# Will this change to a Trainium2 kernel pass its check?

The kernel runs 3 model parts in a row (commandr, nemotron, minicpmd) on the 8 cores of one Trainium2 chip. It is written with Tile and Bass and kept as a source tree under src/, which a build step joins into one file. The check builds it, runs it in the instruction-level simulator with the race detector on, and compares the outputs with a reference. The source before the change passes.

## The change

~~~diff
--- a/src/commandr/layer.py
+++ b/src/commandr/layer.py
@@ -65,7 +65,7 @@
         return exchange.fold_aside(k, y, k.arena.get("c.fold", [P, x.shape[1]], F32)[:], recv, x)
     ps = exchange.fold(k, bank, recv, [x])
     k.nc.scalar.copy(out=y, in_=ps[:])
-def hand_over(k, b, x_next, norm, filler):
+def hand_over(k, b, x_next, norm, filler, flip):
     pipe = gemm.Pipe(k, "c_out")
     pieces = [out.piece(k, b, pipe, j, (1, 2, 3)) for j in range(NEXT_OWN)]
     filler.add(out.piece(k, b, pipe, NEXT_OWN, (4, 5)))
@@ -107,6 +107,7 @@
         r.gather_rows(everyone, mine)
         add_up(k, b, 2, late)
         filler.fill(2)
+        flip()
     k.stream.release(everyone[0:1, 0:16])
 def last_buffers(b):
     i = NEXT_OWN % 2
--- a/src/commandr/plan.py
+++ b/src/commandr/plan.py
@@ -12,7 +12,7 @@
         ],
     ),
     **pack(LOW, [("c.hT", KT * TOKENS * 2, "start", "c.ffn")]),
-    **pack(LOW, [(f"c.{name}{i}", CORES * TOKENS * 2, "c.out0", "c.sum") for i in range(2) for name in ("part", "recv")]),
+    **pack(LOW, [(f"c.{name}{i}", CORES * TOKENS * 2, "c.out0", ("c.out0", "c.sum")[i]) for i in range(2) for name in ("part", "recv")]),
     **pack(
         LOW + 24,
         [
--- a/src/commandr/write.py
+++ b/src/commandr/write.py
@@ -1,20 +1,21 @@
 from src.commandr.config import D, OWN, TOKENS, TT
 from src.common import root, transpose
 from src.common.hw import BF, CORES, P
-def flips(k, b, banks):
-    b.ynat = k.arena.get("c.ynat", [P, TT, OWN, P], BF)
-    jobs = []
-    for tt in range(TT):
-        box = []
-        def start(tt=tt, box=box):
-            src = [b.yT[:, j, tt * P : (tt + 1) * P] for j in range(OWN)]
-            box.append(transpose.blocks(k, "yflip", banks[tt % len(banks)], src, P))
-        jobs.append((0.4, start, lambda tt=tt, box=box: k.nc.scalar.copy(out=b.ynat[:, tt, :, :], in_=box[0][:])))
-    return jobs
-def send(k, b):
-    b.full = k.nc.dram_tensor("c_full", [TOKENS, D], BF)
-    places = b.full[:, :].rearrange("(t p) (j r d) -> p t j r d", p=P, r=CORES, d=P)
-    root.send(k, b.full, lambda r: places[:, :, :, r, :], b.ynat[:])
-def save(k, b, out):
-    k.nc.sync.dma_start(out=out[:, :], in_=b.full[:, :], cond=k.root)
+class Part:
+    def __init__(self, k, b, first, end):
+        self.k, self.b, self.tiles = k, b, range(first, end)
+        self.cols = slice(first * D // OWN, end * D // OWN)
+        self.nat = k.arena.get("c.ynat", [P, TT, len(self.tiles), P], BF, part=TT * first * P * 2)
+    def flip(self, banks):
+        for tt in range(TT):
+            src = [self.b.yT[:, j, tt * P : (tt + 1) * P] for j in self.tiles]
+            ps = transpose.blocks(self.k, "yflip", banks[tt % len(banks)], src, P)
+            self.k.nc.scalar.copy(out=self.nat[:, tt, :, :], in_=ps[:])
+    def send(self):
+        n = (self.cols.stop - self.cols.start)
+        self.full = self.k.nc.dram_tensor(f"c_full{self.tiles[0]}", [TOKENS, n], BF)
+        places = self.full[:, :].rearrange("(t p) (j r d) -> p t j r d", p=P, r=CORES, d=P)
+        root.send(self.k, self.full, lambda r: places[:, :, :, r, :], self.nat[:])
+    def save(self, out):
+        self.k.nc.sync.dma_start(out=out[:, self.cols], in_=self.full[:, :], cond=self.k.root)
 
--- a/src/common/stream.py
+++ b/src/common/stream.py
@@ -1,6 +1,6 @@
 from src.common.hw import BF, F32, P, width
 class Load:
-    def __init__(self, name, shape, source=None, parts=None, begin=None, aside=False):
+    def __init__(self, name, shape, source=None, parts=None, begin=None, aside=None):
         self.name, self.shape = name, shape
         self.aside = aside
         self.parts = parts or [(lambda tile: tile[:], source)]
@@ -16,7 +16,7 @@
     def __init__(self, k, base, size):
         self.k, self.base, self.size = k, base, size
         self.queue = []
-        self.aside = []
+        self.aside = {}
         self.live = {}
         self.sems = {e: [k.tc.alloc_semaphore(f"load_{e}{i}") for i in range(n)] for e, n in LANES.items()}
         self.ration = None
@@ -43,12 +43,12 @@
         self.pump()
     def open_aside(self, name):
         at, size, _, _ = self.k.arena.plan[name]
-        self.aside.append((at - self.base, at - self.base + size))
+        self.aside[name] = (at - self.base, at - self.base + size)
     def room(self, load, nbytes):
-        for i, (at, end) in enumerate(self.aside if load.aside else ()):
-            if at + nbytes <= end:
-                self.aside[i] = (at + nbytes, end)
-                return at
+        at, end = self.aside.get(load.aside, (0, 0))
+        if at + nbytes <= end:
+            self.aside[load.aside] = (at + nbytes, end)
+            return at
         gaps, at = [], 0
         for first, end in sorted((first, end) for first, end, _ in self.live.values() if first >= 0) + [(self.size, 0)]:
             gaps.append((first - at, at))
--- a/src/minicpmd/ffn.py
+++ b/src/minicpmd/ffn.py
@@ -1,23 +1,26 @@
 from src.common import gated, gemm
 from src.common.hw import BF, F32, P
 from src.minicpmd.config import B, FF, FT, KT, LAST
-from src.minicpmd.loads import BLOCKS
+from src.minicpmd.loads import FFN_STEP
 def prepare(k, b):
     b.hid = k.arena.get("m.hid", [P, FT, B], BF)
     k.nc.gpsimd.memset(b.hid[0:LAST, FT - 1, :], 0.0)
 def weight(k, part, t, m):
     at = min(m * P, FF - P)
-    c = next(c for c, cols in BLOCKS if c <= at < c + cols)
-    half = KT // 2
-    return k.stream[f"m.{part}.{c}.{t // half * half}"][:, t % half, at - c : at - c + P]
+    return k.stream[f"m.{part}.{t // FFN_STEP * FFN_STEP}"][:, t % FFN_STEP, at : at + P]
 def hidden(k, b, h, banks):
     nc = k.nc
     both = []
     for part, bank in zip(("gate", "up"), banks):
         ps = k.arena.bank("m" + part, [P, FT, B], F32, bank)
-        for m in range(FT):
-            gemm.accumulate(k, ps[:, m, :], [(weight(k, part, t, m), h[:, t, :]) for t in range(KT)])
-        k.stream.free(*(f"m.{part}.{c}.{i}" for c, _ in BLOCKS for i in (0, KT // 2)))
+        for t in range(KT):
+            for m in range(FT):
+                nc.tensor.matmul(
+                    ps[:, m, :], lhsT=weight(k, part, t, m), rhs=h[:, t, :],
+                    start=t + m == 0, stop=t == KT - 1 and m == FT - 1, skip_group_check=True,
+                )
+            if (t + 1) % FFN_STEP == 0:
+                k.stream.free(f"m.{part}.{t + 1 - FFN_STEP}")
         both.append(ps)
     gate, up = both
     t = k.arena.get("m.gate", [P, FT, B], F32)
--- a/src/minicpmd/loads.py
+++ b/src/minicpmd/loads.py
@@ -2,17 +2,18 @@
 from src.common.stream import Load, in_runs, rows_by_tile
 from src.minicpmd.config import D, FF, FT, HC, KT, LAT, LT, NOPE, OK, OT, QD, ROPE, ST
 STEP = KT // 10
-BLOCKS = [(0, 256), (256, 256), (512, 288)]
+FFN_STEP = 2
+ASIDE = {("up", 14): "aside2", ("up", 16): "aside3", ("up", 18): "aside3"}
 Q_COLS, KV_COLS = HC * QD, LAT + ROPE
 def queries(k):
     w_q, w_kv = k.ins["minicpmd_w_q"], k.ins["minicpmd_w_kv"]
-    res = [Load("m.uk", [P, LT, HC * NOPE], k.ins["minicpmd_w_uk"].rearrange("(c p) h e -> p c (h e)", p=P), aside=True)]
+    res = [Load("m.uk", [P, LT, HC * NOPE], k.ins["minicpmd_w_uk"].rearrange("(c p) h e -> p c (h e)", p=P), aside="aside1")]
     split = STEP * Q_COLS
     wide = lambda ap: ap.rearrange("p (k m) -> p k m", k=STEP)
     for i in range(0, KT, STEP):
         q, kv = (rows_by_tile(w, i, i + STEP) for w in (w_q, w_kv))
         parts = [(lambda t: wide(t[:, 0:split]), q), (lambda t: wide(t[:, split:]), kv)]
-        res.append(Load(f"m.qkv.{i}", [P, STEP * (Q_COLS + KV_COLS)], parts=parts, aside=True))
+        res.append(Load(f"m.qkv.{i}", [P, STEP * (Q_COLS + KV_COLS)], parts=parts, aside="aside1"))
     return res
 def q_weights(k, t, head):
     at = t % STEP * Q_COLS + head * QD
@@ -33,10 +34,9 @@
 def ffn(k):
     res = []
     for part in ("gate", "up"):
-        for c, cols in BLOCKS:
-            src = k.ins[f"minicpmd_w_{part}"][:, c : c + cols]
-            aside = part == "up" and c == BLOCKS[-1][0]
-            res += [Load(f"m.{part}.{c}.{i}", [P, KT // 2, cols], rows_by_tile(src, i, i + KT // 2), aside=aside) for i in (0, KT // 2)]
+        for i in range(0, KT, FFN_STEP):
+            src = rows_by_tile(k.ins[f"minicpmd_w_{part}"], i, i + FFN_STEP)
+            res.append(Load(f"m.{part}.{i}", [P, FFN_STEP, FF], src, aside=ASIDE.get((part, i))))
     w = k.ins["minicpmd_w_down"]
     for m in range(FT):
         first = min(m * P, FF - P)
--- a/src/nemotron/layer.py
+++ b/src/nemotron/layer.py
@@ -29,7 +29,7 @@
     b.own0 = k.arena.get("n.own0", [P, OWN * TOKENS], BF)
     mine = bass.ds(k.vector_pid * (OWN * TOKENS), OWN * TOKENS)
     k.nc.vector.tensor_copy(out=b.own0[:], in_=x.rearrange("p t n -> p (t n)")[:, mine])
-def attend(k, b, opened):
+def attend(k, b, half, opened):
     get = k.arena.get
     b.qraw = get("n.qraw", [P, HEADS, TOKENS], BF)
     b.kraw = get("n.kraw", [P, TOKENS], BF)
@@ -45,7 +45,7 @@
     soft = get("n.soft", [P, 2, 2, HEADS], F32)
     b.soft = soft[:].rearrange("p u a h -> p u a h")
     b.mixT = get("n.mixT", [P, HEADS, TOKENS], BF)
-    qkv.project(k, b, (0, 1, 2))
+    qkv.project(k, b, (0, 1, 2), half)
     r = opened()
     qkv.rotate(k, b, (3, 6, 7))
     qkv.turn_values(k, b, 2)
@@ -80,7 +80,7 @@
     r.gather_rows(everyone, mine)
     r.close()
     last()
-    k.stream.open_aside("aside")
+    k.stream.open_aside("aside1")
     k.stream.release(everyone[0:1, 0:16])
 def feed(k, b):
     get = k.arena.get
@@ -103,6 +103,6 @@
     k.nc.vector.tensor_tensor(out=b.next[:], in0=ps[:].rearrange("p (j t) -> p j t", t=NEXT), in1=b.own1[:, :, 0:NEXT], op=ALU.add)
     r.gather(x_next, b.next[:].rearrange("p j t -> p (j t)"))
     r.close()
-    fill(3)
+    fill(9)
     k.nc.gpsimd.tensor_copy(out=b.yT[:, :, 0:NEXT], in_=b.next[:])
 
--- a/src/nemotron/loads.py
+++ b/src/nemotron/loads.py
@@ -1,24 +1,21 @@
 from src.common.hw import P
 from src.common.stream import Load, rows_by_tile
 from src.nemotron.config import D, HEADS, KT, OWN, UP, UT
-UP_COLS = 3 * P
+UP_STEP = 2
 OUT_COLS = 384
 def qkv(k):
     res = []
     for part, cols in (("q", HEADS * P), ("k", P), ("v", P)):
         for i in range(0, KT, KT // 2):
-            res.append(Load(f"n.{part}.{i}", [P, KT // 2, cols], rows_by_tile(k.ins[f"nemotron_w_{part}"], i, i + KT // 2)))
+            src = rows_by_tile(k.ins[f"nemotron_w_{part}"], i, i + KT // 2)
+            res.append(Load(f"n.{part}.{i}", [P, KT // 2, cols], src, aside=None if part == "q" else "aside0"))
     return res
 def proj(k):
     w = k.ins["nemotron_w_o"]
     return [Load(f"n.o.{i}", [P, KT // 2, OWN * P], rows_by_tile(w, i, i + KT // 2)) for i in range(0, KT, KT // 2)]
 def up(k):
     w = k.ins["nemotron_w_up"]
-    res = []
-    for i in range(0, KT, KT // 2):
-        for c in range(0, UP, UP_COLS):
-            res.append(Load(f"n.up.{c}.{i}", [P, KT // 2, UP_COLS], rows_by_tile(w[:, c : c + UP_COLS], i, i + KT // 2)))
-    return res
+    return [Load(f"n.up.{i}", [P, UP_STEP, UP], rows_by_tile(w, i, i + UP_STEP)) for i in range(0, KT, UP_STEP)]
 def down(k):
     w = k.ins["nemotron_w_down"]
     return [Load(f"n.down.{c}", [P, UT, OUT_COLS], rows_by_tile(w[:, c : c + OUT_COLS], 0, UT)) for c in range(0, D, OUT_COLS)]
--- a/src/nemotron/mlp.py
+++ b/src/nemotron/mlp.py
@@ -1,10 +1,9 @@
 from src.common import gemm
 from src.common.hw import ACT, ALU, CORES, F32, P
-from src.nemotron.config import GROUPS, HEADS, KT, LATE, NEXT, OWN, TOKENS, UP, UT
-from src.nemotron.loads import OUT_COLS, UP_COLS
+from src.nemotron.config import GROUPS, HEADS, KT, LATE, NEXT, OWN, TOKENS, UT
+from src.nemotron.loads import OUT_COLS, UP_STEP
 def up(k, b, banks):
     nc = k.nc
-    half = KT // 2
     sums, early, late, hid, hid2 = (k.tc.alloc_semaphore(f"n_{s}") for s in ("sums", "early", "late", "hid", "hid2"))
     two = [slice(m, min(m + 2, UT)) for m in range(0, UT, 2)]
     tiles = [k.arena.bank("nup", [P, ms.stop - ms.start, TOKENS], F32, bank) for ms, bank in zip(two, banks)]
@@ -14,10 +13,9 @@
             h, place = b.h[kt]
             for ms, ps in zip(two, tiles):
                 for i, m in enumerate(range(ms.start, ms.stop)):
-                    c, o = m * P // UP_COLS, m * P % UP_COLS
                     last = kt == KT - 1 and m == ms.stop - 1
                     res = nc.tensor.matmul(
-                        ps[:, i, :], lhsT=w[c][:, kt % half, o : o + P], rhs=h[:, place, :],
+                        ps[:, i, :], lhsT=w[kt // UP_STEP][:, kt % UP_STEP, m * P : (m + 1) * P], rhs=h[:, place, :],
                         start=kt == 0 and i == 0, stop=last, skip_group_check=True,
                     )
         res.then_inc(sums, 1)
@@ -35,18 +33,16 @@
         square(b.hidB).then_inc(hid2, 1)
     for first, after in GROUPS:
         kts = range(first, after)
-        names = [f"n.up.{c}.{first // half * half}" for c in range(0, UP, UP_COLS)]
-        w = [k.stream[name] for name in names]
+        w = {step: k.stream[f"n.up.{step * UP_STEP}"] for step in {kt // UP_STEP: 0 for kt in kts}}
         end = kts[-1] == KT - 1
-        done = {(sums, 1): [b.h[first][0][:]] + [x[:] for x in w] + ([] if end else whole)}
+        done = {(sums, 1): [b.h[first][0][:]] + [x[:] for x in w.values()] + ([] if end else whole)}
         if end:
             done |= {(early, len(two)): [], (late, len(two)): whole, (hid, 1): [b.hidA[:]], (hid2, 1): [b.hidB[:]]}
         with k.tc.tile_critical(name="up", done=done):
             multiply(kts, w)
             if end:
                 activate()
-        if kts[-1] % half == half - 1:
-            k.stream.free(*names)
+        k.stream.free(*(f"n.up.{kt - UP_STEP + 1}" for kt in kts if (kt + 1) % UP_STEP == 0))
 def operands(k, name, tile, moving):
     c, o = tile * P // OUT_COLS * OUT_COLS, tile * P % OUT_COLS
     w = k.stream[f"n.{name}.{c}"]
--- a/src/nemotron/plan.py
+++ b/src/nemotron/plan.py
@@ -29,9 +29,10 @@
             ("n.rtmp", 2 * TOKENS * 4, "c.out1", "n.attn"),
         ],
     ),
-    **pack(LOW, [("n.x1", WIDE, "n.qkv", "n.norm2")]),
-    **pack(LOW + 9, [("aside", 24 * KB, "n.norm2", "m.q")]),
-    **pack(LOW + 33, [("n.h", WIDE, "n.norm1", "n.qkv")]),
+    **pack(LOW, [("n.x1", WIDE, "n.attn", "n.norm2")]),
+    **pack(LOW + 9, [("aside1", 24 * KB, "n.norm2", "m.q")]),
+    **pack(LOW, [("n.h", WIDE, "n.norm1", "n.qkv")]),
+    **pack(LOW + 33, [("aside0", 9 * KB, "c.out0", "n.qkv")]),
     **pack(LOW + 33, [("n.h2", WIDE, "n.norm2", "n.up")]),
     **pack(LOW + 33, [("n.partB", KT * LATE * 2, "n.down", "n.sum")]),
     **pack(LOW + 54, [("n.own0", ROWS * 2, "c.out0", "n.proj")]),
--- a/src/nemotron/qkv.py
+++ b/src/nemotron/qkv.py
@@ -4,7 +4,7 @@
 HALF = KT // 2
 def weight(k, part, kt, cols):
     return k.stream[f"n.{part}.{kt // HALF * HALF}"][:, kt % HALF, cols]
-def project(k, b, banks):
+def project(k, b, banks, middle):
     nc = k.nc
     low = k.arena.bank("nq", [P, 2, TOKENS], F32, banks[0])
     high = k.arena.bank("nqk", [P, 2, TOKENS], F32, banks[1])
@@ -19,6 +19,8 @@
         if kt % HALF == HALF - 1:
             k.stream.free(*(f"n.{part}.{kt // HALF * HALF}" for part in "qkv"))
             k.stream.hold()
+        if kt == HALF - 1:
+            middle()
     nc.vector.tensor_copy(out=b.kraw[:], in_=high[:, 0, :])
     nc.scalar.copy(out=b.vraw[:], in_=val[:])
     nc.vector.tensor_copy(out=b.qraw[:, 2, :], in_=high[:, 1, :])
--- a/src/schedule.py
+++ b/src/schedule.py
@@ -1,6 +1,8 @@
 from contextlib import ExitStack
 from src import setup
 from src.commandr import layer as commandr
+from src.commandr.config import NEXT_OWN
+from src.commandr.config import OWN as C_OWN
 from src.commandr import write as c_write
 from src.common import norms
 from src.common.hw import BF, CORES, P
@@ -22,12 +24,15 @@
         minicpmd.turn_constants(k, m, 7)
     commandr.project(k, c, constants)
     commandr.feed(k, c)
+    k.stream.open_aside("aside0")
     norms.tables(k)
     n.x0 = k.arena.get("n.x0", [P, OWN, CORES, TOKENS], BF)
     norm = nemotron.column_norm(k, 0)
-    commandr.hand_over(k, c, n.x0, norm, k.filler)
+    c.parts = [c_write.Part(k, c, first, end) for first, end in ((0, NEXT_OWN), (NEXT_OWN, C_OWN))]
+    commandr.hand_over(k, c, n.x0, norm, k.filler, lambda: c.parts[0].flip((3, 2, 1)))
     return norm
 def second_layer(k, c, n, m, norm):
+    c.parts[0].send()
     x = n.x0[:].rearrange("p j r t -> p (j r) t")
     nemotron.normalize(k, n, x, norm, "a", 1)
     nemotron.take_own(k, n, x)
@@ -37,9 +42,9 @@
         r.scatter(recv, part)
     def turn_first_output():
         commandr.add_up(k, c, 3, commandr.ALL, 6)
-        run_jobs(c_write.flips(k, c, (3, 4)))
+        c.parts[1].flip((3, 4, 7))
     norm = nemotron.column_norm(k, 5)
-    r = nemotron.attend(k, n, lambda: nemotron.open_middle(k, n, norm, recv))
+    r = nemotron.attend(k, n, lambda: c.parts[0].save(k.outs[0]), lambda: nemotron.open_middle(k, n, norm, recv))
     nemotron.middle(k, n, r, norm, last_tiles, turn_first_output)
     m.x = k.arena.get("m.x", [P, CORES, OWN * NEXT], BF)
     r = nemotron.open_hand_over(k, n, m.x[:])
@@ -55,11 +60,11 @@
         if s == 0:
             k.filler.drain()
             n_write.scatter(k, n)
-            c_write.send(k, c)
+            c.parts[1].send()
             k.stream.open_aside("aside2")
             k.stream.open_aside("aside3")
         if s == SEQ - 1:
-            c_write.save(k, c, k.outs[0])
+            c.parts[1].save(k.outs[0])
         if s < SEQ:
             run_jobs(cache.flips(k, m, s, (6, 7)))
     def turn_second_output():
~~~

## Review

The diff turns the aside list of src/common/stream.py into a dictionary keyed by region name, and loads now name their region. Starting from that hunk: how do room, open_aside and pump place a load, and what guards the bytes of an aside region against the tile that lay there before?

~~~text
$ cat -n src/common/stream.py | sed -n '1,80p'
1	from src.common.hw import BF, F32, P, width
2	class Load:
3	    def __init__(self, name, shape, source=None, parts=None, begin=None, aside=False):
4	        self.name, self.shape = name, shape
5	        self.aside = aside
6	        self.parts = parts or [(lambda tile: tile[:], source)]
7	        self.begin = begin
8	    @property
9	    def bytes(self):
10	        n = width(BF)
11	        for s in self.shape[1:]:
12	            n *= s
13	        return n
14	LANES = {"sync": 16, "scalar": 3, "gpsimd": 6}
15	class Stream:
16	    def __init__(self, k, base, size):
17	        self.k, self.base, self.size = k, base, size
18	        self.queue = []
19	        self.aside = []
20	        self.live = {}
21	        self.sems = {e: [k.tc.alloc_semaphore(f"load_{e}{i}") for i in range(n)] for e, n in LANES.items()}
22	        self.ration = None
23	        self.gates = {t: k.arena.get(f"k.gate{width(t)}", [1, 16], t) for t in (BF, F32)}
24	    def start(self, tile, parts, engine):
25	        sems = self.sems[engine]
26	        sem = sems.pop(0)
27	        sems.append(sem)
28	        with self.k.tc.tile_critical(name="load", done={(sem, 16 * len(parts)): [tile[:]]}):
29	            for out, source in parts:
30	                getattr(self.k.nc, engine).dma_start(out=out, in_=source).then_inc(sem, 16)
31	    def push(self, loads):
32	        self.queue += loads
33	        self.pump()
34	    def free(self, *names):
35	        for name in names:
36	            del self.live[name]
37	        self.pump()
38	    def hold(self):
39	        self.ration = 0
40	    def release(self, arrival, ration=None):
41	        self.ration = ration
42	        self.k.nc.sync.dma_start(out=self.gates[arrival.dtype][:], in_=arrival)
43	        self.pump()
44	    def open_aside(self, name):
45	        at, size, _, _ = self.k.arena.plan[name]
46	        self.aside.append((at - self.base, at - self.base + size))
47	    def room(self, load, nbytes):
48	        for i, (at, end) in enumerate(self.aside if load.aside else ()):
49	            if at + nbytes <= end:
50	                self.aside[i] = (at + nbytes, end)
51	                return at
52	        gaps, at = [], 0
53	        for first, end in sorted((first, end) for first, end, _ in self.live.values() if first >= 0) + [(self.size, 0)]:
54	            gaps.append((first - at, at))
55	            at = end
56	        return min((gap for gap in gaps if gap[0] >= nbytes), default=(0, None))[1]
57	    def pump(self):
58	        while self.queue and self.ration != 0:
59	            load = self.queue[0]
60	            nbytes = -(-load.bytes // 32) * 32
61	            at = self.room(load, nbytes)
62	            if at is None:
63	                return
64	            self.queue.pop(0)
65	            if self.ration:
66	                self.ration -= 1
67	            tile = self.k.arena.at(load.name, load.shape, BF, self.base + at)
68	            self.live[load.name] = (at, at + nbytes, tile)
69	            if load.begin:
70	                load.begin(tile)
71	                continue
72	            self.start(tile, [(store(tile), source) for store, source in load.parts], "sync")
73	    def __getitem__(self, name):
74	        assert name in self.live, f"{name} is not loaded; the ring holds {sorted(self.live)}"
75	        return self.live[name][2]
76	RUN = 512
77	def in_runs(source):
78	    n = source.shape[1]
79	    cut = lambda x, i: x[:, i : min(n, i + RUN)]
80	    return [(lambda tile, i=i: cut(tile, i), cut(source, i)) for i in range(0, n, RUN)]
~~~

Room takes bytes from the region without asking whether they are free, and lanes are reused in rotation over 16 sync semaphores. From the src/schedule.py hunks: in which order do the open_aside calls and the two output parts run?

~~~text
$ cat -n src/schedule.py | sed -n '1,80p'
1	from contextlib import ExitStack
2	from src import setup
3	from src.commandr import layer as commandr
4	from src.commandr import write as c_write
5	from src.common import norms
6	from src.common.hw import BF, CORES, P
7	from src.minicpmd import cache
8	from src.minicpmd import layer as minicpmd
9	from src.minicpmd import queries
10	from src.minicpmd.config import SEQ
11	from src.nemotron import layer as nemotron
12	from src.nemotron import mlp as n_mlp
13	from src.nemotron import write as n_write
14	from src.nemotron.config import NEXT, OWN, TOKENS
15	def run_jobs(jobs):
16	    for _, start, finish in jobs:
17	        start()
18	        finish()
19	def first_layer(k, c, n, m):
20	    def constants():
21	        nemotron.turn_constants(k, n, (7, 5, 6))
22	        minicpmd.turn_constants(k, m, 7)
23	    commandr.project(k, c, constants)
24	    commandr.feed(k, c)
25	    norms.tables(k)
26	    n.x0 = k.arena.get("n.x0", [P, OWN, CORES, TOKENS], BF)
27	    norm = nemotron.column_norm(k, 0)
28	    commandr.hand_over(k, c, n.x0, norm, k.filler)
29	    return norm
30	def second_layer(k, c, n, m, norm):
31	    x = n.x0[:].rearrange("p j r t -> p (j r) t")
32	    nemotron.normalize(k, n, x, norm, "a", 1)
33	    nemotron.take_own(k, n, x)
34	    recv, part = commandr.last_buffers(c)
35	    def last_tiles(r):
36	        k.filler.drain()
37	        r.scatter(recv, part)
38	    def turn_first_output():
39	        commandr.add_up(k, c, 3, commandr.ALL, 6)
40	        run_jobs(c_write.flips(k, c, (3, 4)))
41	    norm = nemotron.column_norm(k, 5)
42	    r = nemotron.attend(k, n, lambda: nemotron.open_middle(k, n, norm, recv))
43	    nemotron.middle(k, n, r, norm, last_tiles, turn_first_output)
44	    m.x = k.arena.get("m.x", [P, CORES, OWN * NEXT], BF)
45	    r = nemotron.open_hand_over(k, n, m.x[:])
46	    nemotron.normalize(k, n, n.x1[:].rearrange("p r j t -> p (r j) t"), norm, "m", 2)
47	    nemotron.feed(k, n)
48	    def add_fillers():
49	        minicpmd.prepare(k, m)
50	        k.filler.add(queries.absorb_weights(k, m, 3) + n_mlp.down_rest(k, n, (7, 6)))
51	    nemotron.hand_over(k, n, r, m.x[:], add_fillers, k.filler.fill)
52	    k.filler.fill(1)
53	def third_layer(k, c, n, m):
54	    def turn_cache(s):
55	        if s == 0:
56	            k.filler.drain()
57	            n_write.scatter(k, n)
58	            c_write.send(k, c)
59	            k.stream.open_aside("aside2")
60	            k.stream.open_aside("aside3")
61	        if s == SEQ - 1:
62	            c_write.save(k, c, k.outs[0])
63	        if s < SEQ:
64	            run_jobs(cache.flips(k, m, s, (6, 7)))
65	    def turn_second_output():
66	        n_write.add(k, n, (6, 7))
67	        n_write.flip(k, n, 6)
68	    minicpmd.attend(k, m, turn_cache)
69	    minicpmd.finish(k, m, (turn_second_output, lambda: n_write.send(k, n), lambda: n_write.save(k, n, k.outs[1])))
70	def run(tc, ins, outs):
71	    with ExitStack() as stack:
72	        k = setup.context(tc, ins, outs, stack)
73	        c, n, m = setup.start(k)
74	        norm = first_layer(k, c, n, m)
75	        second_layer(k, c, n, m, norm)
76	        third_layer(k, c, n, m)
~~~

From the src/nemotron/plan.py hunk: which tiles share LOW to LOW + 56 with aside0, aside1, n.h and n.x1, and over which phases does each live?

~~~text
$ cat -n src/nemotron/plan.py | sed -n '1,80p'
1	from src.common.hw import CORES, KB, P
2	from src.common.plan import CONST, LOW, pack
3	from src.nemotron.config import HEADS, KT, LATE, NEXT, OWN, TOKENS, TT, UT
4	ROWS = OWN * TOKENS
5	WIDE = KT * TOKENS * 2
6	BUFFERS = {
7	    **pack(CONST + 6.5, [("n.columns", 4 * KT * 4, "start", "end"), ("n.cos", TOKENS * 2, "start", "end"), ("n.sin", TOKENS * 2, "start", "end")]),
8	    **pack(
9	        LOW + 65,
10	        [("n.rows", P * 2, "start", "c.ffn")]
11	        + [(f"n.{part}.table", TT * 32 * 2, "start", "c.ffn") for part in ("cos", "sin")]
12	        + [(f"n.{part}.wide", TT * P * 2, "start", "c.ffn") for part in ("cos", "sin")],
13	    ),
14	    **pack(LOW + 24, [("n.x0", WIDE, "c.out0", "n.norm1")]),
15	    **pack(
16	        LOW + 24,
17	        [
18	            ("n.qraw", HEADS * TOKENS * 2, "c.out1", "n.attn"),
19	            ("n.kraw", TOKENS * 2, "c.out1", "n.attn"),
20	            ("n.qT", HEADS * TOKENS * 2, "c.out1", "n.attn"),
21	            ("n.kT", TOKENS * 2, "c.out1", "n.attn"),
22	            ("n.v", TT * P * 2, "c.out1", "n.attn"),
23	            ("n.pA", HEADS * P * 2, "c.out1", "n.attn"),
24	            ("n.pB", HEADS * TOKENS * 2, "c.out1", "n.attn"),
25	            ("n.pTA", HEADS * TOKENS * 2, "c.out1", "n.attn"),
26	            ("n.pTB", HEADS * 64 * 2, "c.out1", "n.attn"),
27	            ("n.vraw", TOKENS * 2, "c.out1", "n.attn"),
28	            ("n.soft", 64, "c.out1", "n.attn"),
29	            ("n.rtmp", 2 * TOKENS * 4, "c.out1", "n.attn"),
30	        ],
31	    ),
32	    **pack(LOW, [("n.x1", WIDE, "n.qkv", "n.norm2")]),
33	    **pack(LOW + 9, [("aside", 24 * KB, "n.norm2", "m.q")]),
34	    **pack(LOW + 33, [("n.h", WIDE, "n.norm1", "n.qkv")]),
35	    **pack(LOW + 33, [("n.h2", WIDE, "n.norm2", "n.up")]),
36	    **pack(LOW + 33, [("n.partB", KT * LATE * 2, "n.down", "n.sum")]),
37	    **pack(LOW + 54, [("n.own0", ROWS * 2, "c.out0", "n.proj")]),
38	    **pack(LOW + 42, [("n.mixT", HEADS * TOKENS * 2, "n.norm1", "n.proj")]),
39	    **pack(LOW + 33, [("n.mixed", WIDE, "n.attn", "n.proj")]),
40	    **pack(
41	        LOW + 62.25,
42	        [
43	            ("n.sq", OWN * TOKENS * 4, "c.out0", "n.norm2"),
44	            ("n.mine", 2 * TOKENS * 4, "c.out0", "n.norm2"),
45	            ("n.all", 2 * TOKENS * 4, "c.out0", "n.norm2"),
46	            ("n.mean", TOKENS * 4, "c.out0", "n.norm2"),
47	            ("n.rstd", TOKENS * 4, "c.out0", "n.norm2"),
48	        ],
49	    ),
50	    **pack(
51	        LOW + 45,
52	        [
53	            ("n.hidA", UT * NEXT * 2, "n.up", "n.down"),
54	            ("n.hidB", UT * LATE * 2, "n.up", "n.down"),
55	            ("n.partA", KT * NEXT * 2, "n.up", "n.hand"),
56	            ("n.recvA", KT * NEXT * 2, "n.up", "n.hand"),
57	            ("n.yT", ROWS * 2, "n.up", "n.write"),
58	            ("n.next", OWN * NEXT * 2, "n.up", "n.hand"),
59	        ],
60	    ),
61	    **pack(LOW + 72, [("n.own1", ROWS * 4, "n.attn", "n.write")]),
62	    **pack(LOW + 43.25, [("n.send", ROWS * 2, "n.attn", "n.norm2")]),
63	    **pack(LOW + 24, [("n.recvB", KT * LATE * 2, "n.sum", "n.write")]),
64	    **pack(LOW + 40.5, [("n.ynat", TT * OWN * P * 2, "n.write", "n.write")]),
65	}
~~~

The plan moves n.h to LOW and places aside0 at LOW + 33, beside n.x0 at LOW + 24, and schedule.py opens aside0 after commandr.feed. From the imports of src/nemotron/plan.py: which order do the phases have, what does pack do, and does anything verify that tiles live together do not overlap?

~~~text
$ cat -n src/common/plan.py | sed -n '1,80p'
1	from src.common.hw import KB, P
2	ORDER = (
3	    "start",
4	    "c.qkv",
5	    "c.attn",
6	    "c.ffn",
7	    "c.out0",
8	    "n.norm1",
9	    "c.out1",
10	    "c.sum",
11	    "n.qkv",
12	    "n.attn",
13	    "n.proj",
14	    "n.norm2",
15	    "c.write",
16	    "n.up",
17	    "n.down",
18	    "n.hand",
19	    "m.cache",
20	    "m.q",
21	    "n.sum",
22	    "m.attn",
23	    "m.mix",
24	    "n.write",
25	    "m.ffn",
26	    "m.final",
27	    "end",
28	)
29	INDEX = {name: i for i, name in enumerate(ORDER)}
30	CONST, LOW, RING, TOP = 0, 12, 87, 207
31	def pack(base, rows):
32	    out, at = {}, int(base * KB)
33	    for name, size, first, last in rows:
34	        out[name] = (at, size, first, last)
35	        at += -(-size // 32) * 32
36	    return out
37	SHARED = pack(
38	    CONST,
39	    [(f"k.{name}", 2 * P, "start", "end") for name in ("ident", "ones", "mask", "crot", "nrot", "mrot")]
40	    + [("k.columns", 32 * 4, "start", "end"), ("k.gate2", 32, "start", "end"), ("k.gate4", 64, "start", "end")],
41	)
42	SHARED["k.ones32"] = (int(11.5 * KB), 4 * P, "start", "end")
43	SHARED["ring"] = (RING * KB, (TOP - RING) * KB, "start", "end")
~~~

Those nemotron lines showed n.x1, the aside region and n.h stacked from LOW upward. From the src/commandr/plan.py hunk: where do c.part0, c.recv0, c.part1, c.recv1, c.ynat and c.yT lie, and until which phase does each live?

~~~text
$ cat -n src/commandr/plan.py | sed -n '1,60p'
1	from src.commandr.config import FT, HEADS, KT, OWN, TOKENS, TT
2	from src.common.hw import CORES, P
3	from src.common.plan import CONST, LOW, pack
4	BUFFERS = {
5	    **pack(
6	        CONST + 2,
7	        [
8	            ("c.columns", KT * 4, "start", "end"),
9	            ("c.cos", TOKENS * 2, "start", "end"),
10	            ("c.sin", TOKENS * 2, "start", "end"),
11	            ("c.stats", 1024, "start", "c.qkv"),
12	        ],
13	    ),
14	    **pack(LOW, [("c.hT", KT * TOKENS * 2, "start", "c.ffn")]),
15	    **pack(LOW, [(f"c.{name}{i}", CORES * TOKENS * 2, "c.out0", "c.sum") for i in range(2) for name in ("part", "recv")]),
16	    **pack(
17	        LOW + 24,
18	        [
19	            ("c.qraw", HEADS * TOKENS * 2, "start", "c.attn"),
20	            ("c.kraw", TOKENS * 2, "start", "c.attn"),
21	            ("c.qT", HEADS * TOKENS * 2, "start", "c.attn"),
22	            ("c.kT", TOKENS * 2, "start", "c.attn"),
23	            ("c.v", TT * P * 2, "start", "c.attn"),
24	            *((f"c.p{i}", TOKENS * 2, "start", "c.attn") for i in range(4)),
25	            ("c.pT0", TT * TOKENS * 2, "start", "c.attn"),
26	            ("c.pT1", TT * TOKENS * 2, "start", "c.attn"),
27	            ("c.soft", 96, "start", "c.attn"),
28	            ("c.gate0", TOKENS * 4, "start", "c.ffn"),
29	            ("c.gate1", TOKENS * 4, "start", "c.ffn"),
30	        ],
31	    ),
32	    **pack(
33	        LOW + 45,
34	        [
35	            ("c.mixT", HEADS * TOKENS * 2, "start", "c.out1"),
36	            ("c.hidT", FT * TOKENS * 2, "start", "c.out1"),
37	            ("c.xcol", TT * OWN * P * 2, "start", "c.ffn"),
38	            ("c.xT", OWN * TOKENS * 2, "start", "c.sum"),
39	        ],
40	    ),
41	    **pack(LOW + 59.25, [("c.yT", OWN * TOKENS * 2, "c.out0", "n.qkv")]),
42	    **pack(LOW + 43.25, [("c.fold", TOKENS * 4, "c.out0", "c.sum")]),
43	    **pack(LOW + 69, [("c.rtmp", HEADS * P * 4, "start", "c.attn"), ("c.ktmp", P * 4, "start", "c.attn")]),
44	    **pack(
45	        LOW + 59.25,
46	        [("c.rows", P * 2, "start", "c.qkv")]
47	        + [(f"c.{part}.table", TT * 64 * 2, "start", "c.qkv") for part in ("cos", "sin")]
48	        + [(f"c.{part}.wide", TT * P * 2, "start", "c.qkv") for part in ("cos", "sin")],
49	    ),
50	    **pack(LOW + 69, [("c.ynat", TT * OWN * P * 2, "c.sum", "m.attn")]),
51	}
~~~

The nemotron plan gives most sizes in symbols such as KT, TOKENS, NEXT and OWN. From those names in the diff: what values do the size constants, the phase groups and the steps have over the whole of src/?

~~~text
$ grep -rnE '^(SEQ|B|D|KT|HC|QD|LAT|ROPE|NOPE|LT|FF|FT|ST|LAST|OK|OT|STEP|TOKENS|TT|OWN|NEXT_OWN|NEXT|LATE|UP|UT|HEADS|GROUPS|CORES|KB|P|LOW|CONST|RING|[A-Z_]+(, [A-Z_]+)+) *=' src
src/nemotron/config.py:3:TOKENS = 192
src/nemotron/config.py:4:TT = 2
src/nemotron/config.py:5:D = 3072
src/nemotron/config.py:6:KT = D // P
src/nemotron/config.py:7:OWN = KT // CORES
src/nemotron/config.py:8:HEADS = 3
src/nemotron/config.py:9:UP = 9216 // CORES
src/nemotron/config.py:10:UT = UP // P
src/nemotron/config.py:12:NEXT = 32
src/nemotron/config.py:13:LATE = TOKENS - NEXT
src/nemotron/config.py:15:GROUPS = [(0, 1), (1, 3)] + [(t, t + 3) for t in range(3, KT, 3)]
src/nemotron/attention.py:4:LAST = TOKENS - P
src/commandr/norm.py:4:STEP = transpose.BLOCKS
src/commandr/config.py:4:TOKENS = 384
src/commandr/config.py:5:TT = TOKENS // P
src/commandr/config.py:6:D = 4096
src/commandr/config.py:7:KT = D // P
src/commandr/config.py:8:HEADS = 4
src/commandr/config.py:10:FF = 7168 // CORES
src/commandr/config.py:11:FT = FF // P
src/commandr/config.py:12:NEXT = 192
src/commandr/config.py:13:OWN = 4
src/commandr/config.py:14:NEXT_OWN = 3
src/common/plan.py:30:CONST, LOW, RING, TOP = 0, 12, 87, 207
src/common/hw.py:7:P = 128
src/common/hw.py:8:CORES = 8
src/common/hw.py:9:KB = 1024
src/minicpmd/turn.py:3:GROUPS = (NOPE,)
src/minicpmd/config.py:2:B = 32
src/minicpmd/config.py:3:SEQ = B // CORES
src/minicpmd/config.py:4:D = 2560
src/minicpmd/config.py:5:KT = D // P
src/minicpmd/config.py:6:HEADS = 40
src/minicpmd/config.py:7:HC = HEADS // CORES
src/minicpmd/config.py:8:NOPE, ROPE = 64, 32
src/minicpmd/config.py:9:QD = NOPE + ROPE
src/minicpmd/config.py:10:LAT = 256
src/minicpmd/config.py:11:LT = LAT // P
src/minicpmd/config.py:13:ST = PAST // P
src/minicpmd/config.py:14:FF = 6400 // CORES
(48 lines in all)
~~~

The printed lines put c.part0 and c.recv0 at LOW to LOW + 12 (8 * 384 * 2 bytes each), so n.h at LOW reuses their bytes; pack alone verifies nothing. From Stream and Part in the diff: where are loads pushed, held, released and rationed, and where are asides, UP_COLS, BLOCKS and part= used?

~~~text
$ grep -rnE 'stream\.(push|hold|release|open_aside)|open_aside|"(m\.)?aside|\bUP\b|UP_COLS|BLOCKS\b|def (get|at|bank|send|save|scatter|gather|open|close|accept)\(|part=|filler\.(add|fill)|def (fill|drain)' src
src/nemotron/config.py:9:UP = 9216 // CORES
src/nemotron/config.py:10:UT = UP // P
src/nemotron/layer.py:23:    groups = [k.arena.get(name, [P, end - first, TOKENS], BF, part=first * size) for first, end in GROUPS]
src/nemotron/layer.py:67:    k.stream.release(b.mixed[0:1, CORES - 1, 0, 0:16], 2)
src/nemotron/layer.py:83:    k.stream.open_aside("aside")
src/nemotron/layer.py:84:    k.stream.release(everyone[0:1, 0:16])
src/nemotron/mlp.py:3:from src.nemotron.config import GROUPS, HEADS, KT, LATE, NEXT, OWN, TOKENS, UP, UT
src/nemotron/mlp.py:4:from src.nemotron.loads import OUT_COLS, UP_COLS
src/nemotron/mlp.py:17:                    c, o = m * P // UP_COLS, m * P % UP_COLS
src/nemotron/mlp.py:38:        names = [f"n.up.{c}.{first // half * half}" for c in range(0, UP, UP_COLS)]
src/nemotron/plan.py:33:    **pack(LOW + 9, [("aside", 24 * KB, "n.norm2", "m.q")]),
src/nemotron/loads.py:3:from src.nemotron.config import D, HEADS, KT, OWN, UP, UT
src/nemotron/loads.py:4:UP_COLS = 3 * P
src/nemotron/loads.py:19:        for c in range(0, UP, UP_COLS):
src/nemotron/loads.py:20:            res.append(Load(f"n.up.{c}.{i}", [P, KT // 2, UP_COLS], rows_by_tile(w[:, c : c + UP_COLS], i, i + KT // 2)))
src/nemotron/qkv.py:21:            k.stream.hold()
src/nemotron/write.py:5:def scatter(k, b):
src/nemotron/write.py:21:def send(k, b):
src/nemotron/write.py:25:def save(k, b, out):
src/schedule.py:50:        k.filler.add(queries.absorb_weights(k, m, 3) + n_mlp.down_rest(k, n, (7, 6)))
src/schedule.py:51:    nemotron.hand_over(k, n, r, m.x[:], add_fillers, k.filler.fill)
src/schedule.py:52:    k.filler.fill(1)
src/schedule.py:59:            k.stream.open_aside("aside2")
src/schedule.py:60:            k.stream.open_aside("aside3")
src/commandr/norm.py:4:STEP = transpose.BLOCKS
src/commandr/layer.py:12:    k.stream.push(prompt)
src/commandr/layer.py:71:    filler.add(out.piece(k, b, pipe, NEXT_OWN, (4, 5)))
src/commandr/layer.py:83:    def scatter(j, tokens=ALL):
src/commandr/layer.py:94:        k.stream.hold()
src/commandr/layer.py:102:        filler.fill(6)
src/commandr/layer.py:104:        filler.fill(1)
src/commandr/layer.py:109:        filler.fill(2)
src/commandr/layer.py:110:    k.stream.release(everyone[0:1, 0:16])
src/commandr/write.py:14:def send(k, b):
src/commandr/write.py:18:def save(k, b, out):
src/common/transpose.py:2:BLOCKS = 8
src/common/filler.py:17:    def fill(self, us):
src/common/filler.py:20:    def drain(self, keep=0):
src/common/arena.py:26:    def get(self, name, shape, dtype, part=0):
src/common/arena.py:33:    def at(self, name, shape, dtype, offset):
(65 lines in all)
~~~

In the printed lines UP_COLS stands only in files the diff edits, a BLOCKS of src/common/transpose.py stands also in src/commandr/norm.py, and arena.get takes part already. Grep pointed to src/nemotron/layer.py lines 67 and 83, where a ration of 2 and the aside region apply. What are the accesses to n.h at LOW, n.x1 and aside1, and when are buffers declared ready to remote cores?

~~~text
$ cat -n src/nemotron/layer.py | sed -n '20,99p'
20	    return norms.ColumnNorm(k, "n", OWN, TOKENS, bank)
21	def normalize(k, b, x, norm, which, bank):
22	    name, size = {"a": "n.h", "m": "n.h2"}[which], TOKENS * 2
23	    groups = [k.arena.get(name, [P, end - first, TOKENS], BF, part=first * size) for first, end in GROUPS]
24	    b.h = [(g, t - first) for g, (first, end) in zip(groups, GROUPS) for t in range(first, end)]
25	    mean, rstd = (k.arena.get(f"n.{v}", [P, TOKENS], F32)[:] for v in ("mean", "rstd"))
26	    norm.finish(bank, mean, rstd, D, EPS)
27	    norms.column_scale(k, x, groups, mean, rstd, b.columns[f"g_{which}"], b.columns[f"b_{which}"])
28	def take_own(k, b, x):
29	    b.own0 = k.arena.get("n.own0", [P, OWN * TOKENS], BF)
30	    mine = bass.ds(k.vector_pid * (OWN * TOKENS), OWN * TOKENS)
31	    k.nc.vector.tensor_copy(out=b.own0[:], in_=x.rearrange("p t n -> p (t n)")[:, mine])
32	def attend(k, b, opened):
33	    get = k.arena.get
34	    b.qraw = get("n.qraw", [P, HEADS, TOKENS], BF)
35	    b.kraw = get("n.kraw", [P, TOKENS], BF)
36	    b.qT = get("n.qT", [P, HEADS, TOKENS], BF)
37	    b.kT = get("n.kT", [P, TOKENS], BF)
38	    b.v = get("n.v", [P, TT, P], BF)
39	    b.vraw = get("n.vraw", [P, TOKENS], BF)
40	    b.pA = get("n.pA", [P, HEADS, P], BF)
41	    b.pB = get("n.pB", [P, HEADS, TOKENS], BF)
42	    b.pTA = get("n.pTA", [P, HEADS, TOKENS], BF)
43	    b.pTB = get("n.pTB", [P, HEADS, TOKENS - P], BF)
44	    b.rtmp = get("n.rtmp", [P, 2, TOKENS], F32)
45	    soft = get("n.soft", [P, 2, 2, HEADS], F32)
46	    b.soft = soft[:].rearrange("p u a h -> p u a h")
47	    b.mixT = get("n.mixT", [P, HEADS, TOKENS], BF)
48	    qkv.project(k, b, (0, 1, 2))
49	    r = opened()
50	    qkv.rotate(k, b, (3, 6, 7))
51	    qkv.turn_values(k, b, 2)
52	    attention.run(k, b, ((0, 2), (6, 7), 0))
53	    return r
54	def open_middle(k, b, norm, more):
55	    get = k.arena.get
56	    b.mixed = get("n.mixed", [P, CORES, HEADS, TOKENS], BF)
57	    b.x1 = get("n.x1", [P, CORES, OWN, TOKENS], BF)
58	    b.rows = norm.rows_buffers()
59	    return Round(k, [b.mixed[:], b.x1[:], b.rows[1], more], 5).open()
60	def middle(k, b, r, norm, first, last):
61	    get = k.arena.get
62	    b.own1 = get("n.own1", [P, OWN, TOKENS], F32)
63	    send = get("n.send", [P, OWN, TOKENS], BF)
64	    mine, everyone = b.rows
65	    r.gather(b.mixed[:].rearrange("p r g t -> p r (g t)"), b.mixT[:].rearrange("p g t -> p (g t)"))
66	    first(r)
67	    k.stream.release(b.mixed[0:1, CORES - 1, 0, 0:16], 2)
68	    for j in range(OWN):
69	        ps = mlp.project(k, b, j, j % 2)
70	        k.nc.vector.tensor_tensor(out=b.own1[:, j, :], in0=ps[:], in1=b.own0[:, j * TOKENS : (j + 1) * TOKENS], op=ALU.add)
71	        k.nc.scalar.copy(out=send[:, j, :], in_=b.own1[:, j, :])
72	        if j:
73	            norm.sum()
74	        norm.square(send[:, j, :])
75	        if j:
76	            part = slice(0, 2) if j == 1 else slice(2, 3)
77	            r.gather(b.x1[:, :, part, :], send[:, part, :])
78	    norm.sum()
79	    norm.rows()
80	    r.gather_rows(everyone, mine)
81	    r.close()
82	    last()
83	    k.stream.open_aside("aside")
84	    k.stream.release(everyone[0:1, 0:16])
85	def feed(k, b):
86	    get = k.arena.get
87	    b.hidA = get("n.hidA", [P, UT, NEXT], BF)
88	    b.hidB = get("n.hidB", [P, UT, LATE], BF)
89	    b.partA = get("n.partA", [P, CORES, OWN, NEXT], BF)
90	    b.partB = get("n.partB", [P, CORES, OWN, LATE], BF)
91	    b.yT = get("n.yT", [P, OWN, TOKENS], BF)
92	    mlp.up(k, b, (0, 1, 2, 3, 4))
93	    mlp.down_first(k, b, (5, 6))
94	def open_hand_over(k, b, x_next):
95	    b.recvA = k.arena.get("n.recvA", [P, CORES, OWN * NEXT], BF)
96	    return Round(k, [b.recvA[:], x_next], 2).open()
97	def hand_over(k, b, r, x_next, first, fill):
98	    b.next = k.arena.get("n.next", [P, OWN, NEXT], BF)
99	    r.scatter(b.recvA[:], b.partA[:].rearrange("p s j t -> p s (j t)"))
~~~

The grep located get and at in src/common/arena.py, lines 26 and 33, and part exists there. From the new Part class and open_aside: how does the arena make a later tile wait for earlier tiles on the same bytes, and do the two halves of c.ynat count as one tile or two?

~~~text
$ cat -n src/common/arena.py | sed -n '1,70p'
1	from src.common.hw import BANK, KB, width
2	from src.common.plan import INDEX
3	SBUF_BYTES = 207 * KB
4	BANKS = 8
5	def check(plan):
6	    rows = sorted(plan.items(), key=lambda row: row[1][0])
7	    for i, (name, (at, size, first, last)) in enumerate(rows):
8	        assert at % 32 == 0 and 0 <= at and at + size <= SBUF_BYTES, (name, at, size)
9	        assert INDEX[first] <= INDEX[last], name
10	        for other, (at2, _, first2, last2) in rows[i + 1 :]:
11	            if at2 >= at + size:
12	                break
13	            apart = INDEX[last] < INDEX[first2] or INDEX[last2] < INDEX[first]
14	            assert apart, f"{name} and {other} share bytes while both live"
15	class Arena:
16	    def __init__(self, tc, stack, plan):
17	        check(plan)
18	        self.plan = plan
19	        self.taken = set()
20	        self.sbuf = stack.enter_context(tc.sbuf_pool(name="arena", bufs=1))
21	        self.psum = stack.enter_context(tc.psum_pool(name="banks", bufs=1))
22	        self.count = 0
23	    def unique(self, name):
24	        self.count += 1
25	        return f"{name.replace('.', '_')}_{self.count}"
26	    def get(self, name, shape, dtype, part=0):
27	        at, size, _, _ = self.plan[name]
28	        need = width(dtype)
29	        for n in shape[1:]:
30	            need *= n
31	        assert part + need <= size, (name, shape, part + need, size)
32	        return self.at(name, shape, dtype, at + part)
33	    def at(self, name, shape, dtype, offset):
34	        label = self.unique(name)
35	        return self.sbuf.tile(list(shape), dtype, name=label, tag=label, offset=offset)
36	    def bank(self, name, shape, dtype, bank):
37	        need = width(dtype)
38	        for n in shape[1:]:
39	            need *= n
40	        assert bank * BANK + need <= BANKS * BANK, (name, bank, need)
41	        label = self.unique(name)
42	        return self.psum.tile(list(shape), dtype, name=label, tag=label, offset=bank * BANK)
~~~

Arena.check asserts that tiles sharing bytes have separate phases; those of n.h, c.part0, c.recv0, n.x1, n.mixed and aside0 that share bytes are then apart by phase. Open: the DRAM traffic to the root, now two sends and two saves for one. In src/common/root.py, imported by src/commandr/write.py, which semaphore and order guard each?

~~~text
$ cat -n src/common/root.py | sed -n '1,60p'
1	from concourse import mybir
2	from concourse.libnrt import (
3	    TRN2_NUM_CORES_PER_NODE,
4	    PhysicalAddress,
5	    get_dma_mask_from_physical,
6	    logical_to_physical_core_id,
7	)
8	from src.common.hw import CORES, GROUP
9	SLOTS = 4
10	def physical(logical, slot):
11	    return logical_to_physical_core_id(logical, slot, trn_type="TRN2")
12	def engines(arm, sender):
13	    first = arm.logical - arm.logical % CORES
14	    return get_dma_mask_from_physical(physical(first + sender, arm.node_id_4), physical(first, arm.node_id_4))
15	def send(k, full, part, src):
16	    tc = k.tc
17	    dst = full[:, :]
18	    with tc.collective(replica_groups=GROUP, shared_outs=[dst], sems=1, stream="root", alternate_barrier_sems=True) as cc:
19	        (recv,) = cc.sems
20	        for arm in tc.SwitchCoreId([mybir.EngineType.Pool], n=SLOTS * TRN2_NUM_CORES_PER_NODE):
21	            rank = arm.logical % CORES
22	            target = PhysicalAddress.from_phys(physical(arm.logical - rank, arm.node_id_4))
23	            cc.remote_dma(
24	                part(rank), src, remote_sem=recv, pid=target.pnc, routing_id=target.rid,
25	                dma_engine_mask=engines(arm, rank),
26	            )
27	            if rank == 0:
28	                total = sum(bin(engines(arm, r)).count("1") for r in range(CORES))
29	                cc.wait_inc(recv, total, acquire=[dst])
~~~

Those nemotron lines showed Round opening n.mixed and n.x1 after qkv.project. From the hand_over hunk of src/commandr/layer.py: when are c.part0 and c.recv0 last used before n.h takes their bytes, and is c.yT complete for tiles 0 to 2 at flip?

~~~text
$ cat -n src/commandr/layer.py | sed -n '46,116p'
46	    steps((2, 3))
47	    proj[2].evacuate()
48	    qkv.rotate(k, b, 1, (5, 6))
49	def feed(k, b):
50	    b.xcol = residual.load(k)
51	    chunks = ffn.steps(k, b, ((2, 3), (0, 1)))
52	    next(chunks)
53	    qkv.rotate(k, b, TT - 1, (4, 5))
54	    next(chunks)
55	    for _ in attention.steps(k, b):
56	        next(chunks)
57	    b.xT = k.arena.get("c.xT", [P, OWN, TOKENS], BF)
58	    residual.flip(k, b.xcol, b.xT, (4, 5, 6))
59	    for _ in chunks:
60	        pass
61	    buffers.make_out(k, b)
62	def add_up(k, b, j, tokens, bank=None):
63	    recv, x, y = b.recv[j % 2][:, :, tokens], b.xT[:, j, tokens], b.yT[:, j, tokens]
64	    if bank is None:
65	        return exchange.fold_aside(k, y, k.arena.get("c.fold", [P, x.shape[1]], F32)[:], recv, x)
66	    ps = exchange.fold(k, bank, recv, [x])
67	    k.nc.scalar.copy(out=y, in_=ps[:])
68	def hand_over(k, b, x_next, norm, filler):
69	    pipe = gemm.Pipe(k, "c_out")
70	    pieces = [out.piece(k, b, pipe, j, (1, 2, 3)) for j in range(NEXT_OWN)]
71	    filler.add(out.piece(k, b, pipe, NEXT_OWN, (4, 5)))
72	    early, late = slice(0, NEXT), slice(NEXT, TOKENS)
73	    def finish(j, r):
74	        add_up(k, b, j, early if j else ALL, 6 if j == NEXT_OWN - 1 else None)
75	        own = b.yT[:, j, early]
76	        wait = r.gather(x_next[:, j, :, :], own, held=j == 0)
77	        norm.square(own)
78	        return wait
79	    def run(jobs):
80	        for _, start, _ in jobs:
81	            start()
82	    mine, everyone = norm.rows_buffers()
83	    def scatter(j, tokens=ALL):
84	        r.scatter(b.recv[j % 2][:, :, tokens], b.part[j % 2][:, :, tokens])
85	    with Round(k, [t[:] for t in b.recv] + [x_next[:], everyone], 8) as r:
86	        run(pieces[0])
87	        scatter(0)
88	        run(pieces[1])
89	        scatter(1)
90	        added = finish(0, r)
91	        run(pieces[2][:3])
92	        norm.sum()
93	        run(pieces[2][3:6])
94	        k.stream.hold()
95	        finish(1, r)
96	        run(pieces[2][6:])
97	        added()
98	        scatter(2, early)
99	        scatter(2, late)
100	        norm.sum()
101	        add_up(k, b, 1, late)
102	        filler.fill(6)
103	        finish(2, r)
104	        filler.fill(1)
105	        norm.sum()
106	        norm.rows()
107	        r.gather_rows(everyone, mine)
108	        add_up(k, b, 2, late)
109	        filler.fill(2)
110	    k.stream.release(everyone[0:1, 0:16])
111	def last_buffers(b):
112	    i = NEXT_OWN % 2
113	    return b.recv[i][:], b.part[i][:]
~~~

Root.send ends with cc.wait_inc(recv, total, acquire=[dst]) in the arm of rank 0, in a collective opened with alternate_barrier_sems=True; c.part0 and c.recv0 see their last scatter and add_up inside the Round, before flip. Open: what do docs say on reuse of collective semaphores, on remote_dma sources, and on a tile_critical semaphore reused while an earlier load is in flight?

~~~text
$ grep -rnE 'alternate_barrier|remote_dma|shared_outs|barrier sem|tile_critical|done=' docs
(library or docs, not printed)
~~~

The docs grep pointed to docs/trainium-docs/programming-models/02-tile.md: line 147 lets sections share a semaphore because done values count from entry. It did not settle reuse of collective semaphores or release of remote_dma sources; both stay open. Weighed against the closed phase, offset and slice checks, which result does the check give on the changed kernel?

## Verdict

1. Bytes: n.h moves to LOW, n.k and n.v may enter aside0. Arena.check demands separate phases on shared bytes. c.part0 and c.recv0 (6 KB each) end at c.out0, n.h spans n.norm1 to n.qkv, n.x1 starts at n.attn; n.x0 ends at LOW + 33, where aside0 starts. The last buffers are index 3 % 2 = 1, at LOW + 12.
2. Remote writes: recv0 is read by add_up(2) inside the Round, before n.h; open_middle follows qkv.project, as n.mixed over the old n.h did. That close and open cover source and target is likely, not read.
3. c.ynat: the parts take 2304 and 768 bytes of 3072, disjoint. flip follows add_up(2, late), so c.yT tiles 0 to 2 are issued complete.
4. Slices: GROUPS and steps of 2 keep each n.up load until its odd tile; room returns no aside for a load naming none. aside1 opens after last(), as before.
5. PSUM: one start per bank with skip_group_check is the form mlp.up already used.
6. Weightiest: a third root.send with alternate_barrier_sems=True; an entry barrier likely separates uses, but this is open, as is the number of loads in flight on 16 lanes beyond the done counts. aside2 and aside3 sizes were not read; loads that do not fit go to the ring.
7. No hazard was seen to fire: passes.

Forecast: passes.

## The check

~~~text
tile_stack_commandr_nemotron_minicpmd.py: 50 modules, 2108 lines
Relative error of output 0 in the simulator: 4.578e-03
Relative error of output 1 in the simulator: 8.293e-03
Relative error of output 2 in the simulator: 8.812e-03
1 passed
~~~

## What the pass rests on

The kernel passed, all three outputs within the check. Candidate: the flip in hand_over, the new reader of c.yT tiles 0 to 2, placed after the fold of the late tokens of tile 2. Which lines of the changed src/commandr/layer.py now stand between finish(2, r) and the end of the Round?

~~~text
$ cat -n src/commandr/layer.py | sed -n '62,116p'
62	def add_up(k, b, j, tokens, bank=None):
63	    recv, x, y = b.recv[j % 2][:, :, tokens], b.xT[:, j, tokens], b.yT[:, j, tokens]
64	    if bank is None:
65	        return exchange.fold_aside(k, y, k.arena.get("c.fold", [P, x.shape[1]], F32)[:], recv, x)
66	    ps = exchange.fold(k, bank, recv, [x])
67	    k.nc.scalar.copy(out=y, in_=ps[:])
68	def hand_over(k, b, x_next, norm, filler, flip):
69	    pipe = gemm.Pipe(k, "c_out")
70	    pieces = [out.piece(k, b, pipe, j, (1, 2, 3)) for j in range(NEXT_OWN)]
71	    filler.add(out.piece(k, b, pipe, NEXT_OWN, (4, 5)))
72	    early, late = slice(0, NEXT), slice(NEXT, TOKENS)
73	    def finish(j, r):
74	        add_up(k, b, j, early if j else ALL, 6 if j == NEXT_OWN - 1 else None)
75	        own = b.yT[:, j, early]
76	        wait = r.gather(x_next[:, j, :, :], own, held=j == 0)
77	        norm.square(own)
78	        return wait
79	    def run(jobs):
80	        for _, start, _ in jobs:
81	            start()
82	    mine, everyone = norm.rows_buffers()
83	    def scatter(j, tokens=ALL):
84	        r.scatter(b.recv[j % 2][:, :, tokens], b.part[j % 2][:, :, tokens])
85	    with Round(k, [t[:] for t in b.recv] + [x_next[:], everyone], 8) as r:
86	        run(pieces[0])
87	        scatter(0)
88	        run(pieces[1])
89	        scatter(1)
90	        added = finish(0, r)
91	        run(pieces[2][:3])
92	        norm.sum()
93	        run(pieces[2][3:6])
94	        k.stream.hold()
95	        finish(1, r)
96	        run(pieces[2][6:])
97	        added()
98	        scatter(2, early)
99	        scatter(2, late)
100	        norm.sum()
101	        add_up(k, b, 1, late)
102	        filler.fill(6)
103	        finish(2, r)
104	        filler.fill(1)
105	        norm.sum()
106	        norm.rows()
107	        r.gather_rows(everyone, mine)
108	        add_up(k, b, 2, late)
109	        filler.fill(2)
110	        flip()
111	    k.stream.release(everyone[0:1, 0:16])
112	def last_buffers(b):
113	    i = NEXT_OWN % 2
114	    return b.recv[i][:], b.part[i][:]
~~~

Part.flip in src/commandr/write.py transposes slices of c.yT by token block, and the diff replaced that file. Which slices of c.yT does the changed flip read, in which banks, and with which engine does it copy them to the c.ynat part?

~~~text
$ cat -n src/commandr/write.py | sed -n '1,25p'
1	from src.commandr.config import D, OWN, TOKENS, TT
2	from src.common import root, transpose
3	from src.common.hw import BF, CORES, P
4	class Part:
5	    def __init__(self, k, b, first, end):
6	        self.k, self.b, self.tiles = k, b, range(first, end)
7	        self.cols = slice(first * D // OWN, end * D // OWN)
8	        self.nat = k.arena.get("c.ynat", [P, TT, len(self.tiles), P], BF, part=TT * first * P * 2)
9	    def flip(self, banks):
10	        for tt in range(TT):
11	            src = [self.b.yT[:, j, tt * P : (tt + 1) * P] for j in self.tiles]
12	            ps = transpose.blocks(self.k, "yflip", banks[tt % len(banks)], src, P)
13	            self.k.nc.scalar.copy(out=self.nat[:, tt, :, :], in_=ps[:])
14	    def send(self):
15	        n = (self.cols.stop - self.cols.start)
16	        self.full = self.k.nc.dram_tensor(f"c_full{self.tiles[0]}", [TOKENS, n], BF)
17	        places = self.full[:, :].rearrange("(t p) (j r d) -> p t j r d", p=P, r=CORES, d=P)
18	        root.send(self.k, self.full, lambda r: places[:, :, :, r, :], self.nat[:])
19	    def save(self, out):
20	        self.k.nc.sync.dma_start(out=out[:, self.cols], in_=self.full[:, :], cond=self.k.root)
~~~

add_up without a bank goes to exchange.fold_aside, which src/commandr/layer.py imports. The question is whether c.yT has any other writer or reader of the late tokens of tile 2 before the flip. Which lines in src/ name yT of the first layer, make_out and fold_aside?

~~~text
$ grep -rnE 'b\.yT|c\.yT|def make_out|def fold_aside|fold_aside\(' src
src/nemotron/layer.py:91:    b.yT = get("n.yT", [P, OWN, TOKENS], BF)
src/nemotron/layer.py:107:    k.nc.gpsimd.tensor_copy(out=b.yT[:, :, 0:NEXT], in_=b.next[:])
src/nemotron/write.py:13:        k.nc.vector.tensor_tensor(out=b.yT[:, j, late], in0=ps[:], in1=b.own1[:, j, late], op=ALU.add)
src/nemotron/write.py:19:        ps = transpose.blocks(k, "nflip", bank, [b.yT[:, j, t * P : t * P + rows] for j in range(OWN)], rows)
src/commandr/layer.py:63:    recv, x, y = b.recv[j % 2][:, :, tokens], b.xT[:, j, tokens], b.yT[:, j, tokens]
src/commandr/layer.py:65:        return exchange.fold_aside(k, y, k.arena.get("c.fold", [P, x.shape[1]], F32)[:], recv, x)
src/commandr/layer.py:75:        own = b.yT[:, j, early]
src/commandr/plan.py:41:    **pack(LOW + 59.25, [("c.yT", OWN * TOKENS * 2, "c.out0", "n.qkv")]),
src/commandr/buffers.py:22:def make_out(k, b):
src/commandr/buffers.py:26:    b.yT = get("c.yT", [P, OWN, TOKENS], BF)
src/commandr/write.py:11:            src = [self.b.yT[:, j, tt * P : (tt + 1) * P] for j in self.tiles]
src/common/exchange.py:31:def fold_aside(k, out, tmp, recv, more):
~~~

The changed lines 107 to 110 of src/commandr/layer.py put add_up(k, b, 2, late) before flip(), and add_up at line 63 is the first layer's one path into c.yT in the printed list. Does the check fail once flip() is traced before that fold?

Traced at line 110 of src/commandr/layer.py, flip reads what the fold at line 108 writes: columns 192 to 383 of tile 2 of c.yT. Part.flip transposes 128-column blocks of tiles 0 to 2, and for tile 2 the second and third block reach past column 192. Traced before the fold, the transposes read bytes of c.yT that nothing has written through that tensor, and the fold then waits for them instead. The kernel should fail with a bad read in the transposes of tile 2.

~~~diff
--- a/src/commandr/layer.py
+++ b/src/commandr/layer.py
@@ -105,9 +105,9 @@
         norm.sum()
         norm.rows()
         r.gather_rows(everyone, mine)
+        flip()
         add_up(k, b, 2, late)
         filler.fill(2)
-        flip()
     k.stream.release(everyone[0:1, 0:16])
 def last_buffers(b):
     i = NEXT_OWN % 2
~~~

Bad read: the simulator should report a PE transpose reading c_yT bytes, tile 2 from column 192 on, that are uninitialized or potentially conflicting with another tensor; the build itself likely succeeds.

~~~text
tile_stack_commandr_nemotron_minicpmd.py: 50 modules, 2108 lines
E   concourse.bass_interp.WorkerFailure: Worker process crashed during simulation: 1 (exit code 1), 2 (exit code 1), 3 (exit code 1), 4 (exit code 1), 5 (exit code 1), 6 (exit code 1), 7 (exit code 1)
E   Worker 1 raised RuntimeError: This instruction reads c_yT_190_2169, but c_sin_wide_44_241, which shares some of its bytes, wrote some of them last. On the chip the read gets c_sin_wide_44_241's data there. This simulation keeps the two tensors in separate arrays, so it would get what c_yT_190_2169's own array holds. (A tensor has an array of its own if a remote DMA names it and the run has two or more worker processes, if it is not an internal tile, and always under BASS_SIM_TILE_ARENA=0.) To read c_yT_190_2169's data, move the write of c_sin_wide_44_241 after this read. To read c_sin_wide_44_241's data, read it through c_sin_wide_44_241. If the kernel does not use those bytes, read only the part that c_yT_190_2169 wrote, or write them through c_yT_190_2169 first.
E   caused by RuntimeError: in instruction I-10450: OpDebugInfo(OpDebugInfoData { op_name: None, tensorizer_id: None, filename: Some("tile_stack_commandr_nemotron_minicpmd.py"), lineno: Some(798), bass_funcname: Some("common_transpose__blocks"), kernel_name: Some("test_tile_stack_commandr_nemotron_minicpmd:timed_kernel"), 
E   (The other workers' errors are in this exception's `raised`, and on stderr.)
1 failed
~~~

## Why

In src/commandr/layer.py, hand_over traces flip() after add_up(k, b, 2, late), which writes columns 192 to 383 of tile 2 of c.yT. In src/commandr/write.py this flip reads tiles 0 to 2 in blocks of 128 columns, so two blocks of tile 2 need that fold. With this order the check passed. With flip() traced before that fold and filler.fill(2), worker 1 reported a read of c_yT in common_transpose__blocks, some of whose bytes c_sin_wide had written last; in src/commandr/plan.py c.sin.wide covers those columns of tile 2. No run isolates the new place of n.h, the aside regions, the smaller loads or the additional root.send. In these runs, transposing c.yT held where the folds writing the transposed columns were traced first, and failed where one of them was traced afterwards.

Read before the verdict: src/common/stream.py:1-80, src/schedule.py:1-80, src/nemotron/plan.py:1-80, src/common/plan.py:1-80, src/commandr/plan.py:1-60, src/nemotron/layer.py:20-99, src/common/arena.py:1-70, src/common/root.py:1-60, src/commandr/layer.py:46-116.
